# Will this change to a Trainium2 kernel pass its check?

The kernel runs 3 model parts in a row (vitl, musicgen, llama1b) on the 8 cores of one Trainium2 chip. It is written with Tile and Bass and kept as a source tree under src/, which a build step joins into one file. The check builds it, runs it in the instruction-level simulator with the race detector on, and compares the outputs with a reference. The source before the change passes.

## The change

~~~diff
--- a/src/common/exchange.py
+++ b/src/common/exchange.py
@@ -26,6 +26,6 @@
         self._arrives(slot + w.h, inc, out)
     def normed(self, w):
         self.gather_half(4, w, w.yn, w.norm)
-    def result(self, w, out, slot):
-        self.gather_half(slot, w, w.top, out)
+    def result(self, w, rows, out, slot):
+        self.gather_half(slot, w, rows, out)
 
--- a/src/common/mlp.py
+++ b/src/common/mlp.py
@@ -1,13 +1,10 @@
 from src.common.mix import send_tile
 from src.common.ops import group, tile
 def up_half(k, s, w, weight, act):
-    for pair in (0, 1):
-        bank = k.banks.of(w.h, pair, 1)
-        for i in (0, 1):
-            m = 2 * pair + i
-            group(k, s, bank[:, 192 * i : 192 * i + 192], [(weight[:, j, 128 * m : 128 * m + 128], w.hT[:, j, :]) for j in range(8)])
-        for i in (0, 1):
-            act(s, w, 2 * pair + i, bank[:, 192 * i : 192 * i + 192])
+    for m in range(4):
+        bank = k.banks.of(w.h, m // 2, m % 2)[:, 0:192]
+        group(k, s, bank, [(weight[:, j, 128 * m : 128 * m + 128], w.hT[:, j, :]) for j in range(8)])
+        act(s, w, m, bank)
 def down_half(k, s, w, weight):
     for t in (0, 1):
         send_tile(k, s, w, t, [(w.hidT[:, m, tile(t)], weight[:, m, :]) for m in range(4)])
--- a/src/common/owner.py
+++ b/src/common/owner.py
@@ -18,24 +18,22 @@
             if t == 1:
                 s.pe(ins)
     return banks
-def top_part(k, s, w, banks, done):
+def top_part(k, s, top, banks, done):
     nc = k.nc
     for i in (1, 0):
         nc.scalar.wait_ge(*done(i))
-        a = s.act(nc.scalar.activation(out=w.top[:, LR[i]], in_=banks[i], func=F.Copy))
-    s.ends(s.act, w.top)
+        a = s.act(nc.scalar.activation(out=top[:, LR[i]], in_=banks[i], func=F.Copy))
+    s.ends(s.act, top)
     return a
-def own_norm(k, s, w, banks, eps, low, meanwhile):
+def own_norm(k, s, w, out, banks, eps, low):
     nc, m = k.nc, w.moments
     nc.vector.wait_ge(s.pe.sem, s.pe.n)
     stat = s.dve(nc.vector.bn_stats(out=m.raw[0:OWN, 0, :], in_=banks[0]))
     pe, act, dve = s.pe, s.act, s.dve
-    top = top_part(k, s, w, banks, lambda i: (pe.sem, pe.n) if i else (dve.sem, stat))
+    top = top_part(k, s, out, banks, lambda i: (pe.sem, pe.n) if i else (dve.sem, stat))
     nc.vector.wait_ge(act.sem, top - 1)
     s.dve(nc.vector.bn_stats(out=m.raw[0:OWN, 1, :], in_=banks[1]))
     r, b = scales(k, s, m, OWN, eps)
-    if meanwhile is not None:
-        meanwhile(s)
     if w.h:
         nc.scalar.wait_ge(s.pool.sem, b)
         s.act(nc.scalar.activation(out=w.yn[:, LEFT], in_=banks[0], func=F.Identity, bias=m.rs[0:OWN, 1:2], scale=m.rs[0:OWN, 0:1]))
@@ -49,24 +47,23 @@
     s.ends(s.act, w.yn)
     if low:
         nc.vector.wait_ge(act.sem, a)
-        s.dve(nc.vector.tensor_tensor(out=w.low[:, LEFT], in0=banks[0], in1=w.top[:, LEFT], op=A.subtract))
-        s.dve(nc.vector.tensor_tensor(out=w.low[:, RIGHT], in0=banks[1], in1=w.top[:, RIGHT], op=A.subtract))
-def own(k, name, w, residual, eps=None, low=False, meanwhile=None):
+        s.dve(nc.vector.tensor_tensor(out=w.low[:, LEFT], in0=banks[0], in1=out[:, LEFT], op=A.subtract))
+        s.dve(nc.vector.tensor_tensor(out=w.low[:, RIGHT], in0=banks[1], in1=out[:, RIGHT], op=A.subtract))
+def own(k, name, w, residual, eps=None, low=False, out=None):
+    out = w.top if out is None else out
     with k.section(name) as s:
         banks = sum_rows(k, s, w, residual)
         if eps is None:
             pe, n = s.pe, s.pe.n
-            top_part(k, s, w, banks, lambda i: (pe.sem, n))
-            if meanwhile is not None:
-                meanwhile(s)
+            top_part(k, s, out, banks, lambda i: (pe.sem, n))
         else:
-            own_norm(k, s, w, banks, eps, low, meanwhile)
+            own_norm(k, s, w, out, banks, eps, low)
             s.until(s.dve, *w.moments.all())
             s.until(s.pool, *w.moments.all(), k.consts.power)
             s.until(s.act, w.moments.rs)
         for count in (s.act, s.dve):
             s.until(count, k.banks.of(w.h, 0, 0), k.banks.of(w.h, 0, 1))
         s.until(s.pe, *w.recv, k.consts.sel)
-        s.until(s.dve, *([w.low, w.top] if low else []))
-        s.until(s.pe, *k.tensors_of(*(x for pair in residual for x in pair), but=[w.top, w.low] if low else [w.top]))
+        s.until(s.dve, *([w.low, out] if low else []))
+        s.until(s.pe, *k.tensors_of(*(x for pair in residual for x in pair), but=[out, w.low] if low else [out]))
 
--- a/src/musicgen/attn.py
+++ b/src/musicgen/attn.py
@@ -2,11 +2,10 @@
 from src.common.mix import mix_half
 from src.common.project import q_and_k, values
 from src.common.softmax import softmax_half
-def heads(k, p, h, flip=True):
+def heads(k, p, h):
     w = k.half[h]
     with k.section(f"mg_heads{h}") as s:
-        if flip:
-            flip_half(k, s, w)
+        flip_half(k, s, w)
         flipped(k, s, w)
         hT = lambda j: w.hT[:, j, :]
         q_and_k(k, s, w, hT, p.wq, p.wk, p.bias[:, 0:1], p.bias[:, 1:2])
--- a/src/musicgen/cross.py
+++ b/src/musicgen/cross.py
@@ -3,17 +3,19 @@
 from src.common.project import q_and_k
 from src.common.softmax import softmax_half
 from src.musicgen.config import SOURCE
-def rows(k, p, h, flip=True):
-    w, nc = k.half[h], k.nc
-    with k.section(f"mg_cross_rows{h}") as s:
-        if flip:
-            flip_half(k, s, w)
+def query(k, p, h):
+    w = k.half[h]
+    with k.section(f"mg_query{h}") as s:
+        flip_half(k, s, w)
         flipped(k, s, w)
         q_and_k(k, s, w, lambda j: w.hT[:, j, :], p.cq, None, p.cbias[:], None)
-        nc.tensor.wait_ge(s.dve.sem, s.dve.n)
+        s.until(s.pe, p.cq)
+        s.until(s.dve, w.qT, p.cbias, k.banks.of(h, 0, 1))
+def rows(k, p, h):
+    w = k.half[h]
+    with k.section(f"mg_cross_rows{h}") as s:
         softmax_half(k, s, w, lambda t: [(p.kT, SOURCE)])
-        s.until(s.pe, p.cq, p.kT)
-        s.until(s.dve, p.cbias)
+        s.until(s.pe, p.kT)
 def mix(k, p, h):
     w = k.half[h]
     with k.section(f"mg_cross_mix{h}") as s:
--- a/src/musicgen/mlp.py
+++ b/src/musicgen/mlp.py
@@ -1,11 +1,10 @@
 from src.common.flip import flip_half, flipped
 from src.common.mlp import down_half, up_half
 from src.common.ops import F
-def up(k, p, h, flip=True):
+def up(k, p, h):
     w, nc = k.half[h], k.nc
     with k.section(f"mg_up{h}") as s:
-        if flip:
-            flip_half(k, s, w)
+        flip_half(k, s, w)
         flipped(k, s, w)
         def act(s, w, m, bank):
             nc.scalar.wait_ge(s.pe.sem, s.pe.n)
@@ -13,7 +12,7 @@
         up_half(k, s, w, p.up, act)
         s.ends(s.act, w.hidT)
         s.until(s.pe, p.up)
-        s.until(s.act, p.ubias, k.banks.of(h, 0, 1), k.banks.of(h, 1, 1))
+        s.until(s.act, p.ubias, *k.banks.half(h))
 def down(k, p, h):
     w = k.half[h]
     with k.section(f"mg_down{h}") as s:
--- a/src/musicgen/own.py
+++ b/src/musicgen/own.py
@@ -1,11 +1,11 @@
 from src.common.owner import own
 from src.musicgen.config import EPS
-def after_attention(k, p, h, meanwhile=None):
+def after_attention(k, p, h, before):
     w = k.half[h]
-    own(k, f"mg_own{h}", w, [(k.consts.ident[0:24, 0:24], w.top)], EPS, low=True, meanwhile=meanwhile)
-def after_cross(k, p, h, meanwhile=None):
+    own(k, f"mg_own{h}", w, [(k.consts.ident[0:24, 0:24], before)], EPS, low=True)
+def after_cross(k, p, h):
     w, eye = k.half[h], k.consts.ident[0:24, 0:24]
-    own(k, f"mg_own_cross{h}", w, [(eye, w.top), (eye, w.low)], EPS, low=True, meanwhile=meanwhile)
+    own(k, f"mg_own_cross{h}", w, [(eye, w.top), (eye, w.low)], EPS, low=True)
 def result(k, p, h):
     w, eye = k.half[h], k.consts.ident[0:24, 0:24]
     own(k, f"mg_out{h}", w, [(eye, w.top), (eye, w.low)])
--- a/src/musicgen/prepare.py
+++ b/src/musicgen/prepare.py
@@ -21,9 +21,6 @@
     return [([p.wq, p.wk, p.wv], p.vec, "b_a", p.bias, None), ([p.cq], p.vec, "b_c", p.cbias, None)]
 def later_products(p):
     return [([p.up], p.vec, "b_m", p.ubias, None)]
-def heads(k, p):
-    fold.scale(k, "mg_scale_a", [p.wq, p.wk, p.wv], p.vec, "g_a")
-def later(k, p):
-    fold.scale(k, "mg_scale_c", [p.cq], p.vec, "g_c")
-    fold.scale(k, "mg_scale_m", [p.up], p.vec, "g_m")
+def scale(k, p, name, gain):
+    fold.scale(k, f"mg_scale_{name}", [getattr(p, name)], p.vec, gain)
 
--- a/src/schedule.py
+++ b/src/schedule.py
@@ -41,9 +41,8 @@
     first, second = k.half
     x, llama = k.x, l.loads()
     enter(k, v, m, l, llama)
-    for h in (0, 1):
-        vitl_attn.rows(k, v, h)
     for w in k.half:
+        vitl_attn.rows(k, v, w.h)
         vitl_attn.mix(k, v, w.h)
         x.scatter_half(w)
     fold.products(k, "vitl_fold", [vitl_mlp.products(v)], 3)
@@ -56,39 +55,49 @@
         x.normed(w)
     consts.preload(k, F.Sigmoid)
     fold.products(k, "mg_fold", mg_prepare.products(m), 3)
+    k.stream.pump(m.loads()[9:], "mg_load_mlp", behind=[second.norm])
+    vitl_mlp.up(k, v, 0)
+    vitl_mlp.down(k, v, 0)
+    x.scatter_half(first)
     fold.biases(k, "mg_fold_out", mg_prepare.products(m), 3)
-    mg_prepare.source(k, m)
-    k.stream.pump(m.loads()[9:], "mg_load_mlp", behind=[second.norm])
-    for w in k.half:
-        vitl_mlp.up(k, v, w.h)
-        vitl_mlp.down(k, v, w.h)
-        x.scatter_half(w)
-    mg_prepare.heads(k, m)
+    mg_prepare.scale(k, m, "wq", "g_a")
+    vitl_mlp.up(k, v, 1)
+    mg_prepare.scale(k, m, "wk", "g_a")
+    vitl_mlp.down(k, v, 1)
+    x.scatter_half(second)
+    mg_prepare.scale(k, m, "wv", "g_a")
     for w in k.half:
         vitl_own.result(k, v, w.h)
         x.normed(w)
     consts.preload(k, F.Exp)
+    mg_prepare.source(k, m)
+    for w in k.half:
+        x.result(w, v.y[w.h], w.rows, 6)
     k.stream.pump(llama[0:2], "llama_load0", behind=[second.norm])
-    for h in (0, 1):
-        mg_attn.heads(k, m, h)
-        mg_attn.rows(k, m, h)
-    for w in k.half:
-        mg_attn.mix(k, m, w.h)
-        x.scatter_half(w)
-    for w in k.half:
-        x.result(w, w.rows, 6)
+    mg_attn.heads(k, m, 0)
+    mg_attn.rows(k, m, 0)
+    mg_attn.heads(k, m, 1)
+    mg_attn.mix(k, m, 0)
+    x.scatter_half(first)
+    mg_attn.rows(k, m, 1)
     fold.products(k, "mg_fold_m", mg_prepare.later_products(m), 3)
     fold.biases(k, "mg_fold_m_out", mg_prepare.later_products(m), 3)
-    mg_prepare.later(k, m)
+    mg_prepare.scale(k, m, "cq", "g_c")
+    mg_attn.mix(k, m, 1)
+    x.scatter_half(second)
     for w in k.half:
-        mg_own.after_attention(k, m, w.h)
+        mg_own.after_attention(k, m, w.h, v.y[w.h])
         x.normed(w)
     k.stream.pump(llama[2:4], "llama_load2", behind=[second.norm])
-    for h in (0, 1):
-        mg_cross.rows(k, m, h)
-    for w in k.half:
-        mg_cross.mix(k, m, w.h)
-        x.scatter_half(w)
+    mg_cross.query(k, m, 0)
+    mg_cross.rows(k, m, 0)
+    mg_cross.query(k, m, 1)
+    mg_cross.mix(k, m, 0)
+    x.scatter_half(first)
+    mg_cross.rows(k, m, 1)
+    mg_prepare.scale(k, m, "up", "g_m")
+    mg_cross.mix(k, m, 1)
+    x.scatter_half(second)
     store(k, outs[0], 0, first.rows)
     store(k, outs[0], 1, second.rows)
     for w in k.half:
@@ -102,18 +111,18 @@
     mg_mlp.up(k, m, 1)
     l.vec.widen()
     mg_own.result(k, m, 0)
-    x.result(first, first.rows1, 4)
+    x.result(first, first.top, first.rows1, 4)
     mg_mlp.down(k, m, 1)
     x.scatter_half(second)
     consts.preload(k, F.Silu)
+    llama_rows.pick(k, l)
     k.stream.pump(llama[6:12], "llama_load6", behind=[first.rows1])
     llama_rows.flip(k, l)
-    llama_rows.pick(k, l)
     store(k, outs[1], 0, first.rows1)
     llama_rows.scale(k, l)
     llama_gate.gate(k, l)
     mg_own.result(k, m, 1)
-    x.result(second, second.rows1, 4)
+    x.result(second, second.top, second.rows1, 4)
     store(k, outs[1], 1, second.rows1)
     for q in (0, 1):
         llama_down.down(k, l, q)
--- a/src/vitl/mlp.py
+++ b/src/vitl/mlp.py
@@ -10,11 +10,10 @@
         s.dve(k.nc.vector.tensor_scalar(out=p.bgate[:], in0=p.bup[:], scalar1=GATE, scalar2=None, op0=A.mult))
         s.until(s.dve, p.bup, p.bgate)
     fold.scale(k, "vitl_scale", [p.up], p.vec, "g_m")
-def up(k, p, h, flip=True):
+def up(k, p, h):
     w, nc, freed = k.half[h], k.nc, {}
     with k.section(f"vitl_up{h}") as s:
-        if flip:
-            flip_half(k, s, w)
+        flip_half(k, s, w)
         flipped(k, s, w)
         def act(s, w, m, bank):
             gate = p.gate[m % 2]
@@ -22,16 +21,13 @@
             if m >= 2:
                 nc.scalar.wait_ge(s.dve.sem, freed[m - 2])
             n = s.act(nc.scalar.activation(out=gate[:], in_=bank, func=F.Sigmoid, bias=p.bgate[:, m : m + 1], scale=GATE))
-            if m % 2:
-                nc.vector.wait_ge(s.act.sem, n)
-                for i in (m - 1, m):
-                    src = k.banks.of(w.h, m // 2, 1)[:, 192 * (i % 2) : 192 * (i % 2) + 192]
-                    freed[i] = s.dve(nc.vector.scalar_tensor_tensor(out=w.hidT[:, i, :], in0=src, scalar=p.bup[:, i : i + 1], in1=p.gate[i % 2][:], op0=A.add, op1=A.mult))
+            nc.vector.wait_ge(s.act.sem, n)
+            freed[m] = s.dve(nc.vector.scalar_tensor_tensor(out=w.hidT[:, m, :], in0=bank, scalar=p.bup[:, m : m + 1], in1=gate[:], op0=A.add, op1=A.mult))
         up_half(k, s, w, p.up, act)
         s.ends(s.dve, w.hidT)
         s.until(s.pe, p.up)
         s.until(s.act, p.bgate)
-        s.until(s.dve, p.bup, *p.gate, k.banks.of(h, 0, 1), k.banks.of(h, 1, 1))
+        s.until(s.dve, p.bup, *p.gate, *k.banks.half(h))
 def down(k, p, h):
     w = k.half[h]
     with k.section(f"vitl_down{h}") as s:
--- a/src/vitl/own.py
+++ b/src/vitl/own.py
@@ -4,7 +4,7 @@
 def after_attention(k, p, h):
     eye, ones = k.consts.ident[0:24, 0:24], k.consts.ones[:]
     own(k, f"vitl_own{h}", k.half[h], [(eye, p.xown[h]), (ones, p.bo)], EPS, low=True)
-def result(k, p, h, meanwhile=None):
+def result(k, p, h):
     w, eye = k.half[h], k.consts.ident[0:24, 0:24]
-    own(k, f"vitl_out{h}", w, [(eye, w.top), (eye, w.low), (k.consts.ones[:], p.bdown)], NEXT_EPS, meanwhile=meanwhile)
+    own(k, f"vitl_out{h}", w, [(eye, w.top), (eye, w.low), (k.consts.ones[:], p.bdown)], NEXT_EPS, out=p.y[h])
 
--- a/src/vitl/plan.py
+++ b/src/vitl/plan.py
@@ -14,6 +14,7 @@
         self.n = [entry(f"xn{c}", [128, 1024]) for c in range(3)]
         self.hT = entry("xT", [128, 8, 384])
         self.xown = [entry(f"xown{h}", [OWN, 1024]) for h in (0, 1)]
+        self.y = [a.place("vitl_entry", f"vitl_y{h}", [OWN, 1024], BF16, at=2048 * h) for h in (0, 1)]
         self.bo, self.bdown = entry("vitl_bo", [1, 1024]), entry("vitl_bdown", [1, 1024])
         self.gate = [a.place("flipT", f"vitl_gate{t}", [128, 192], F32, at=1536 * t) for t in (0, 1)]
         self.moments = [Moments(k, "vitl_entry", f"mx{c}") for c in range(3)]
~~~

## Review

The diff adds v.y in src/vitl/plan.py, placed in "vitl_entry" at 2048 * h, as a second home for the rows that w.top held. The question for this look is which tiles src/vitl/plan.py places in the same region and at which offsets.

~~~text
$ cat -n src/vitl/plan.py | sed -n '1,40p'
1	from src.common.norm import Moments
2	from src.common.ops import BF16, F32, OWN
3	from src.common.vectors import Columns, Vectors, over_channels
4	class Plan:
5	    def __init__(self, k):
6	        a, ins = k.arena, k.ins
7	        i = self.ins = {n.removeprefix("vitl_"): ins[n] for n in ins if n.startswith("vitl_")}
8	        self.wq, self.wk, self.wv = (a.place(f"vitl_{n}", f"vitl_{n}", [128, 8, 128], BF16) for n in ("wq", "wk", "wv"))
9	        self.wo = a.place("vitl_wo", "vitl_wo", [128, 1024], BF16)
10	        self.up = a.place("vitl_up", "vitl_up", [128, 8, 512], BF16)
11	        self.down = a.place("vitl_down", "vitl_down", [128, 4, 1024], BF16)
12	        entry = lambda name, shape, dtype=BF16: a.place("vitl_entry", name, shape, dtype)
13	        self.x = [entry(f"x{c}", [128, 1024]) for c in range(3)]
14	        self.n = [entry(f"xn{c}", [128, 1024]) for c in range(3)]
15	        self.hT = entry("xT", [128, 8, 384])
16	        self.xown = [entry(f"xown{h}", [OWN, 1024]) for h in (0, 1)]
17	        self.bo, self.bdown = entry("vitl_bo", [1, 1024]), entry("vitl_bdown", [1, 1024])
18	        self.gate = [a.place("flipT", f"vitl_gate{t}", [128, 192], F32, at=1536 * t) for t in (0, 1)]
19	        self.moments = [Moments(k, "vitl_entry", f"mx{c}") for c in range(3)]
20	        c = over_channels
21	        self.first = Vectors(k, "vitl", [("g_a", c(i["g_a"][:])), ("b_a", c(i["b_a"][:]))])
22	        self.vec = Vectors(k, "vitl_m", [("g_m", c(i["g_m"][:])), ("b_m", c(i["b_m"][:]))])
23	        self.cols = Columns(k, "vitl", [(n, i[b][:].unsqueeze(0)) for n, b in (("bq", "b_q"), ("bk", "b_k"), ("bv", "b_v"), ("bup", "b_up"))])
24	        self.bup = a.place("const", "vitl_up_bias", [128, 4], F32)
25	        self.bgate = a.place("const", "vitl_gate_bias", [128, 4], F32)
26	    def loads(self):
27	        i = self.ins
28	        t = lambda n: i[n][:, :].rearrange("(p j) e -> p j e", j=8)
29	        return [(self.wk, t("w_k")), (self.wq, t("w_q")), (self.wv, t("w_v")), (self.wo, i["w_o"][:, :]), (self.up, t("w_up")),
30	                (self.bo, i["b_o"][:].unsqueeze(0)), (self.down, i["w_down"][:, :].rearrange("(m p) e -> p m e", p=128)),
31	                (self.bdown, i["b_down"][:].unsqueeze(0))]
~~~

The plan puts x0..x2 first in vitl_entry through the same place() without at, so y at 0 and 2048 likely lies over x0 and x1, and vitl_gate lies in flipT at 0 and 1536. The question from the place() calls is where the regions are sized and what other tiles name vitl_entry or flipT.

~~~text
$ grep -rnE 'vitl_entry|flipT|def place|def until|def ends|def tensors_of|at=' src
src/vitl/plan.py:12:        entry = lambda name, shape, dtype=BF16: a.place("vitl_entry", name, shape, dtype)
src/vitl/plan.py:18:        self.gate = [a.place("flipT", f"vitl_gate{t}", [128, 192], F32, at=1536 * t) for t in (0, 1)]
src/vitl/plan.py:19:        self.moments = [Moments(k, "vitl_entry", f"mx{c}") for c in range(3)]
src/musicgen/plan.py:12:        self.mem = a.place("vitl_entry", "mem", [128, 768], BF16)
src/musicgen/plan.py:13:        self.memT = a.place("vitl_entry", "memT", [128, 6, 128], BF16)
src/schedule.py:34:    k.flipT = [k.arena.place("flipT", f"flipT{t}", [128, 768], BF16) for t in (0, 1)]
src/common/mix.py:17:                ins = nc.tensor.matmul(bank[r, 0:TILE], lhsT=v[0:n, r], rhs=k.flipT[t][0:n, col : col + TILE], start=i == 0, stop=i == len(vs) - 1)
src/common/mix.py:24:    s.until(s.pe, *b.probs, *k.flipT, w.mixT, wo, k.consts.ident)
src/common/mix.py:36:        return s.act.sem, s.act(nc.scalar.activation(out=k.flipT[t][0:n, 0:cols], in_=bank[0:n, 0:cols], func=F.Copy))
src/common/mix.py:38:    return s.dve.sem, s.dve(nc.vector.tensor_copy(out=k.flipT[t][0:n, 0:cols], in_=bank[0:n, 0:cols]))
src/common/arena.py:19:    "flipT": 2 * 1536,
src/common/arena.py:33:PLAN["vitl_entry"] = PLAN["llama_down"]
src/common/arena.py:41:    def place(self, region, name, shape, dtype, at=None):
src/common/work.py:6:        tiles = lambda region, name: [place(region, f"{name}{2 * h + t}", [TILE, 1024], BF16, at=(2 * h + t) * 2048) for t in (0, 1)]
src/common/work.py:16:        self.probs = [place("probs", f"probs{2 * h + t}", [TILE, 2, 384], BF16, at=(2 * h + t) * 1536) for t in (0, 1)]
src/common/work.py:17:        self.hidT = place("probs", f"hidT{h}", [128, 4, HALF], BF16, at=3072 * h)
src/common/work.py:19:        self.yn = place("send", f"yn{h}", [OWN, 1024], BF16, at=4096 * h)
src/common/core.py:23:    def ends(self, count, *tensors):
src/common/core.py:25:    def until(self, count, *tensors):
src/common/core.py:42:    def tensors_of(self, *views, but=()):
src/common/vectors.py:29:        self.row = k.arena.place("vitl_entry", f"{layer}_row", [1, width], BF16)
src/common/exchange.py:18:            out, rows, remote_sem=self.cc.sems[slot], repeat="R i f -> S (R i) f")
src/common/exchange.py:25:            out[:], rows[:], remote_sem=self.cc.sems[slot + w.h], repeat="R (t i) f -> S (R i) t f", sizes={"t": 2})
src/build.py:181:    def place(name):
src/llama1b/plan.py:8:        pieces = lambda n, shape: [a.place(f"llama_{n}", f"llama_{n}{i}", shape, BF16, at=8192 * i) for i in range(4)]
src/llama1b/plan.py:16:        self.y = [a.place("probs", f"l_y{q}", [12, 1024], BF16, at=0) if q == 0 else hid("y1", [12, 1024]) for q in (0, 1)]
~~~

The diff reorders src/schedule.py, so the question here is the order of sections before the change, in which the hunks are to be set.

~~~text
$ cat -n src/schedule.py | sed -n '1,80p'
1	import concourse.bass as bass
2	from concourse import mybir
3	from src.common import consts, fold
4	from src.common.core import Core
5	from src.common.exchange import Exchange
6	from src.common.ops import BF16, F
7	from src.common.stream import Stream
8	from src.common.work import Half
9	from src.llama1b import down as llama_down
10	from src.llama1b import gate as llama_gate
11	from src.llama1b import rows as llama_rows
12	from src.llama1b.plan import Plan as LlamaPlan
13	from src.musicgen import attn as mg_attn
14	from src.musicgen import cross as mg_cross
15	from src.musicgen import mlp as mg_mlp
16	from src.musicgen import own as mg_own
17	from src.musicgen import prepare as mg_prepare
18	from src.musicgen.plan import Plan as MgPlan
19	from src.vitl import attn as vitl_attn
20	from src.vitl import enter as vitl_enter
21	from src.vitl import mlp as vitl_mlp
22	from src.vitl import own as vitl_own
23	from src.vitl.plan import Plan as VitlPlan
24	E = mybir.EngineType
25	def store(k, out, h, rows):
26	    for t in (0, 1):
27	        at = 96 * (2 * h + t)
28	        k.nc.sync.dma_start(out=out[at : at + 96, :], in_=rows[:, t, :])
29	def run(tc, ins, outs):
30	    k = Core(tc, ins, outs)
31	    k.ds = bass.ds
32	    k.stream = Stream(k)
33	    k.half = [Half(k, h) for h in (0, 1)]
34	    k.flipT = [k.arena.place("flipT", f"flipT{t}", [128, 768], BF16) for t in (0, 1)]
35	    v, m, l = VitlPlan(k), MgPlan(k), LlamaPlan(k)
36	    k.x = Exchange(k, [t for w in k.half for t in (*w.recv, w.norm, w.rows, w.rows1)])
37	    with tc.manual_schedule(engines={E.Activation, E.DVE, E.Pool, E.SP}):
38	        stages(k, v, m, l, outs)
39	    k.x.close()
40	def stages(k, v, m, l, outs):
41	    first, second = k.half
42	    x, llama = k.x, l.loads()
43	    enter(k, v, m, l, llama)
44	    for h in (0, 1):
45	        vitl_attn.rows(k, v, h)
46	    for w in k.half:
47	        vitl_attn.mix(k, v, w.h)
48	        x.scatter_half(w)
49	    fold.products(k, "vitl_fold", [vitl_mlp.products(v)], 3)
50	    v.vec.widen()
51	    m.vec.widen()
52	    fold.biases(k, "vitl_fold_out", [vitl_mlp.products(v)], 3)
53	    vitl_mlp.prepare(k, v)
54	    for w in k.half:
55	        vitl_own.after_attention(k, v, w.h)
56	        x.normed(w)
57	    consts.preload(k, F.Sigmoid)
58	    fold.products(k, "mg_fold", mg_prepare.products(m), 3)
59	    fold.biases(k, "mg_fold_out", mg_prepare.products(m), 3)
60	    mg_prepare.source(k, m)
61	    k.stream.pump(m.loads()[9:], "mg_load_mlp", behind=[second.norm])
62	    for w in k.half:
63	        vitl_mlp.up(k, v, w.h)
64	        vitl_mlp.down(k, v, w.h)
65	        x.scatter_half(w)
66	    mg_prepare.heads(k, m)
67	    for w in k.half:
68	        vitl_own.result(k, v, w.h)
69	        x.normed(w)
70	    consts.preload(k, F.Exp)
71	    k.stream.pump(llama[0:2], "llama_load0", behind=[second.norm])
72	    for h in (0, 1):
73	        mg_attn.heads(k, m, h)
74	        mg_attn.rows(k, m, h)
75	    for w in k.half:
76	        mg_attn.mix(k, m, w.h)
77	        x.scatter_half(w)
78	    for w in k.half:
79	        x.result(w, w.rows, 6)
80	    fold.products(k, "mg_fold_m", mg_prepare.later_products(m), 3)
~~~

The grep showed vitl_entry also holding mem, memT and the _row tiles, with the region set equal to llama_down at src/common/arena.py:33. The place() calls that carry at= are in the list too. The question is how place() treats at, overlap and the cursor, and how large the regions are.

~~~text
$ cat -n src/common/arena.py | sed -n '1,70p'
1	from src.common.ops import BF16, F32
2	SIZE = {BF16: 2, F32: 4}
3	BASE, END = 16512, 229344
4	KB = 1024
5	WEIGHTS = {
6	    "vitl_wq": 2 * KB, "vitl_wk": 2 * KB, "vitl_wv": 2 * KB, "vitl_wo": 2 * KB,
7	    "vitl_up": 8 * KB, "vitl_down": 8 * KB,
8	    "mg_wq": 2 * KB, "mg_wk": 2 * KB, "mg_wv": 2 * KB, "mg_wo": 2 * KB,
9	    "mg_cq": 2 * KB, "mg_ck": 1536, "mg_cv": 1536, "mg_co": 2 * KB,
10	    "mg_up": 8 * KB, "mg_down": 8 * KB,
11	    "llama_gate": 32 * KB, "llama_up": 32 * KB, "llama_down": 32 * KB,
12	}
13	WORK = {
14	    "norm": 4 * 2 * KB,
15	    "hT": 2 * 3 * KB,
16	    "send": 4 * 2 * KB,
17	    "recv": 4 * 2 * KB,
18	    "probs": 4 * 1536,
19	    "flipT": 2 * 1536,
20	    "heads": 3840,
21	    "own": 4 * 2 * KB,
22	    "const": 4 * KB,
23	}
24	def _ends(start, sizes):
25	    out = {}
26	    for name, size in sizes.items():
27	        out[name] = (start, start + size)
28	        start += size
29	    return out, start
30	PLAN, _w = _ends(0, WEIGHTS)
31	_work, _top = _ends(_w, WORK)
32	PLAN |= _work
33	PLAN["vitl_entry"] = PLAN["llama_down"]
34	PLAN["vitl_rows"] = (PLAN["llama_down"][0] + 6 * KB, PLAN["llama_down"][0] + 14 * KB)
35	PLAN["mg_rows"] = (PLAN["mg_wq"][0], PLAN["mg_wo"][1])
36	PLAN["llama_hid"] = (PLAN["vitl_up"][0], PLAN["vitl_down"][1])
37	assert BASE + _top <= END, BASE + _top - END
38	class Arena:
39	    def __init__(self, nc):
40	        self.nc, self.used = nc, {}
41	    def place(self, region, name, shape, dtype, at=None):
42	        lo, hi = PLAN[region]
43	        size = SIZE[dtype]
44	        for n in shape[1:]:
45	            size *= n
46	        if at is None:
47	            at = self.used.get(region, 0)
48	            self.used[region] = at + (size + 31) // 32 * 32
49	        assert lo + at + size <= hi, (region, name, at, size, hi - lo)
50	        return self.nc.alloc_sbuf_tensor_at(name, list(shape), dtype, offset=BASE + lo + at)
~~~

The printed src/schedule.py:40-80 shows the old section order with both vitl_attn.rows before the mixes. The diff leans on section and on until, ends and tensors_of, which the grep puts in src/common/core.py:23-42. The question is what these set at the end of a section.

~~~text
$ cat -n src/common/core.py | sed -n '1,75p'
1	from concourse import mybir
2	from src.common.arena import Arena
3	from src.common.banks import Banks
4	ENGINES = ("pe", "act", "dve", "pool", "sp")
5	SETS = 8
6	class Count:
7	    def __init__(self, sem):
8	        self.sem, self.n = sem, 0
9	    def __call__(self, ins, by=1):
10	        ins.then_inc(self.sem, by)
11	        self.n += by
12	        return self.n
13	class Section:
14	    def __init__(self, core, name):
15	        self.core, self.name, self.done, self.last = core, name, {}, []
16	        turn = core.turn % SETS
17	        core.turn += 1
18	        self.counts = self.pe, self.act, self.dve, self.pool, self.sp = [Count(s) for s in core.sets[turn]]
19	    def __enter__(self):
20	        self.guard = self.core.tc.tile_critical(name=self.name, done=self.done)
21	        self.guard.__enter__()
22	        return self
23	    def ends(self, count, *tensors):
24	        self.done.setdefault((count.sem, count.n), []).extend(t[:] for t in tensors)
25	    def until(self, count, *tensors):
26	        self.last.append((count, tensors))
27	    def rest(self, *tensors):
28	        self.last += [(count, tensors) for count in self.counts]
29	    def __exit__(self, *exc):
30	        for count, tensors in [*self.last, *((count, ()) for count in self.counts)]:
31	            if count.n:
32	                self.done.setdefault((count.sem, count.n), []).extend(t[:] for t in tensors)
33	        return self.guard.__exit__(*exc)
34	class Core:
35	    def __init__(self, tc, ins, outs):
36	        self.tc, self.nc, self.ins, self.outs = tc, tc.nc, ins, outs
37	        self.arena, self.banks = Arena(tc.nc), Banks(tc.nc)
38	        self.sets = [[tc.alloc_semaphore(f"s{i}_{e}") for e in ENGINES] for i in range(SETS)]
39	        self.turn = 0
40	    def section(self, name):
41	        return Section(self, name)
42	    def tensors_of(self, *views, but=()):
43	        found = {v.tensor.name: v.tensor for v in (x[:] for x in views)}
44	        for t in but:
45	            found.pop(t[:].tensor.name, None)
46	        return list(found.values())
~~~

The same grep puts the uses of k.flipT in src/common/mix.py:17 to 38, and the diff interleaves mix of one half with heads and rows of the other. The question is which banks, tiles and waits mix, send_tile and flip there use.

~~~text
$ cat -n src/common/mix.py | sed -n '1,75p'
1	from src.common.banks import b16
2	from src.common.ops import A, F, LEFT, RIGHT, TILE, tile
3	from src.common.warm import MIX, warm
4	def mix_half(k, s, w, values, wo, bias):
5	    nc, b = k.nc, w
6	    flipped, mixed = {}, {}
7	    for t in (0, 1):
8	        flipped[t] = flip_rows(k, s, w, t, values(t))
9	    warm(k, s, k.banks.of(w.h, 0, 1), MIX[w.h])
10	    for t in (0, 1):
11	        nc.tensor.wait_ge(*flipped[t])
12	        bank, vs = k.banks.of(w.h, t, 1), values(t)
13	        for head in (0, 1):
14	            r = slice(64 * head, 64 * head + 64)
15	            for i, (v, n) in enumerate(vs):
16	                col = (head * len(vs) + i) * TILE
17	                ins = nc.tensor.matmul(bank[r, 0:TILE], lhsT=v[0:n, r], rhs=k.flipT[t][0:n, col : col + TILE], start=i == 0, stop=i == len(vs) - 1)
18	        m = s.pe(ins)
19	        nc.vector.wait_ge(s.pe.sem, m)
20	        mixed[t] = s.dve(nc.vector.tensor_scalar(out=w.mixT[:, tile(t)], in0=bank[:, 0:TILE], scalar1=bias, scalar2=None, op0=A.add))
21	    for t in (0, 1):
22	        nc.tensor.wait_ge(s.dve.sem, mixed[t])
23	        send_tile(k, s, w, t, [(w.mixT[:, tile(t)], wo[:])])
24	    s.until(s.pe, *b.probs, *k.flipT, w.mixT, wo, k.consts.ident)
25	    s.until(s.dve, *k.tensors_of(bias))
26	def flip_rows(k, s, w, t, vs):
27	    nc, b = k.nc, w
28	    bank, n = b16(k.banks.of(w.h, t, 0)), vs[0][1]
29	    for head in (0, 1):
30	        for i in range(len(vs)):
31	            col = (head * len(vs) + i) * TILE
32	            ins = nc.tensor.transpose(bank[0:n, col : col + TILE], b.probs[t][:, head, n * i : n * i + n], k.consts.ident[0:TILE, 0:TILE])
33	    p, cols = s.pe(ins), 2 * len(vs) * TILE
34	    if t == 0:
35	        nc.scalar.wait_ge(s.pe.sem, p)
36	        return s.act.sem, s.act(nc.scalar.activation(out=k.flipT[t][0:n, 0:cols], in_=bank[0:n, 0:cols], func=F.Copy))
37	    nc.vector.wait_ge(s.pe.sem, p)
38	    return s.dve.sem, s.dve(nc.vector.tensor_copy(out=k.flipT[t][0:n, 0:cols], in_=bank[0:n, 0:cols]))
39	def send_tile(k, s, w, t, pairs):
40	    nc = k.nc
41	    left, right = k.banks.of(w.h, t, 0), k.banks.of(w.h, t, 1)
42	    for bank, cols in ((left, LEFT), (right, RIGHT)):
43	        for i, (lhsT, rhs) in enumerate(pairs):
44	            ins = nc.tensor.matmul(bank[0:TILE, :], lhsT=lhsT, rhs=rhs[:, cols], start=i == 0, stop=i == len(pairs) - 1)
45	        n = s.pe(ins)
46	    nc.scalar.wait_ge(s.pe.sem, n - 1)
47	    s.act(nc.scalar.activation(out=w.send[t][:, LEFT], in_=left[0:TILE, :], func=F.Copy))
48	    nc.vector.wait_ge(s.pe.sem, n)
49	    s.dve(nc.vector.tensor_copy(out=w.send[t][:, RIGHT], in_=right[0:TILE, :]))
50	    s.ends(s.act, w.send[t], left)
51	    s.ends(s.dve, w.send[t], right)
~~~

The arena shows place() with at= leaves the cursor alone, so y is 0 to 4096 over x0 and x1, clear of vitl_rows at 6144; the done map holds releases by count; send_tile uses both banks of each tile. The diff moves mg_fold_out behind up and down of half 0 and widens up to the banks of(h, t, 0). The question is who uses of().

~~~text
$ grep -rnE 'banks|\b(bank|def) .*(return|of|half|acc)\b' src
src/vitl/mlp.py:28:                    src = k.banks.of(w.h, m // 2, 1)[:, 192 * (i % 2) : 192 * (i % 2) + 192]
src/vitl/mlp.py:34:        s.until(s.dve, p.bup, *p.gate, k.banks.of(h, 0, 1), k.banks.of(h, 1, 1))
src/vitl/enter.py:1:from src.common.banks import b16
src/vitl/enter.py:39:            warm(k, s, k.banks[2 * c], WARM[c])
src/vitl/enter.py:40:            lo, hi = (b16(k.banks[2 * c + i]) for i in (0, 1))
src/vitl/enter.py:53:        s.until(s.dve, p.hT, p.first.wide, *k.banks.t[0:6:2])
src/vitl/enter.py:54:        s.until(s.act, p.hT, p.first.wide, *k.banks.t[1:6:2])
src/vitl/enter.py:60:            warm(k, s, k.banks.of(h, 0, 1), HEADS_WARM)
src/vitl/enter.py:64:        s.until(s.dve, w.qT, w.kT, p.cols.wide, k.banks.of(h, 0, 1))
src/vitl/enter.py:65:        s.until(s.act, w.v, k.banks.of(h, 1, 1))
src/musicgen/mlp.py:16:        s.until(s.act, p.ubias, k.banks.of(h, 0, 1), k.banks.of(h, 1, 1))
src/musicgen/attn.py:15:        s.until(s.dve, w.qT, w.kT, p.bias, k.banks.of(h, 0, 1))
src/musicgen/attn.py:16:        s.until(s.act, w.v, k.banks.of(h, 1, 1))
src/musicgen/prepare.py:1:from src.common.banks import b16
src/musicgen/prepare.py:5:    nc, bank = k.nc, k.banks[3]
src/common/flip.py:1:from src.common.banks import b16
src/common/flip.py:4:def flip_half(k, s, w):
src/common/flip.py:6:    warm(k, s, k.banks.of(w.h, 0, 0), FLIP[w.h])
src/common/flip.py:8:        bank = b16(k.banks.of(w.h, t, 0))
src/common/flip.py:20:    s.ends(s.dve, w.hT, k.banks.of(w.h, 0, 0))
src/common/flip.py:21:    s.ends(s.act, w.hT, k.banks.of(w.h, 1, 0))
src/common/mix.py:1:from src.common.banks import b16
src/common/mix.py:4:def mix_half(k, s, w, values, wo, bias):
src/common/mix.py:9:    warm(k, s, k.banks.of(w.h, 0, 1), MIX[w.h])
src/common/mix.py:12:        bank, vs = k.banks.of(w.h, t, 1), values(t)
src/common/mix.py:28:    bank, n = b16(k.banks.of(w.h, t, 0)), vs[0][1]
src/common/mix.py:41:    left, right = k.banks.of(w.h, t, 0), k.banks.of(w.h, t, 1)
src/common/owner.py:8:    banks = [k.banks.of(w.h, 0, i)[0:OWN, :] for i in (0, 1)]
src/common/owner.py:9:    for bank, cols in zip(banks, LR):
src/common/owner.py:13:        warm(k, s, k.banks.of(w.h, 1, 0), OWN_WARM[w.h])
src/common/owner.py:14:        s.until(s.pe, k.banks.of(w.h, 1, 0))
src/common/owner.py:16:        for bank, cols in zip(banks, LR):
src/common/owner.py:20:    return banks
src/common/owner.py:21:def top_part(k, s, w, banks, done):
src/common/owner.py:25:        a = s.act(nc.scalar.activation(out=w.top[:, LR[i]], in_=banks[i], func=F.Copy))
src/common/owner.py:28:def own_norm(k, s, w, banks, eps, low, meanwhile):
src/common/owner.py:31:    stat = s.dve(nc.vector.bn_stats(out=m.raw[0:OWN, 0, :], in_=banks[0]))
src/common/owner.py:33:    top = top_part(k, s, w, banks, lambda i: (pe.sem, pe.n) if i else (dve.sem, stat))
src/common/owner.py:35:    s.dve(nc.vector.bn_stats(out=m.raw[0:OWN, 1, :], in_=banks[1]))
src/common/owner.py:41:        s.act(nc.scalar.activation(out=w.yn[:, LEFT], in_=banks[0], func=F.Identity, bias=m.rs[0:OWN, 1:2], scale=m.rs[0:OWN, 0:1]))
(86 lines in all)
~~~

The diff puts up and down of half 0, among others, between fold.products and fold.biases and splits fold.scale by weight. The question is where products leaves its sums and which bank the argument 3 names.

~~~text
$ cat -n src/common/fold.py | sed -n '1,60p'
1	from src.common.ops import A, group
2	def products(k, name, parts, bank):
3	    bank = k.banks[bank]
4	    with k.section(name) as s:
5	        col = 0
6	        for weights, vec, bias, out, more in parts:
7	            for w in weights:
8	                for m in range(w.shape[2] // 128):
9	                    group(k, s, bank[:, col : col + 1], [(w[:, j, 128 * m : 128 * m + 128], vec.bf16(bias)[:, j : j + 1]) for j in range(8)])
10	                    col += 1
11	            s.until(s.pe, *weights, vec.raw)
12	        s.until(s.pe, bank)
13	def biases(k, name, parts, bank):
14	    nc, bank, col = k.nc, k.banks[bank], 0
15	    with k.section(name) as s:
16	        for weights, vec, bias, out, more in parts:
17	            src = bank[:, col : col + out.shape[1]]
18	            col += out.shape[1]
19	            if more is None:
20	                s.dve(nc.vector.tensor_copy(out=out[:], in_=src))
21	            else:
22	                s.dve(nc.vector.tensor_tensor(out=out[:], in0=src, in1=more, op=A.add))
23	                s.until(s.dve, *k.tensors_of(more))
24	            s.ends(s.dve, out)
25	        s.until(s.dve, bank)
26	def scale(k, name, weights, vec, gain):
27	    with k.section(name) as s:
28	        for w in weights:
29	            for j in range(8):
30	                s.dve(k.nc.vector.tensor_scalar(out=w[:, j, :], in0=w[:, j, :], scalar1=vec[gain][:, j : j + 1], scalar2=None, op0=A.mult))
31	            s.ends(s.dve, w)
32	        s.until(s.dve, vec.wide)
~~~

The fold lines show products leaving its columns in k.banks[3] and biases reading that bank in a later section, while src/common/mix.py:41 and src/common/mlp.py in the diff write the banks of half 0 in between. The bank list did not show the mapping. The question is which indexes k.banks.of(0, t, i) gives.

~~~text
$ cat -n src/common/banks.py | sed -n '1,25p'
1	from src.common.ops import BF16, F32
2	class Banks:
3	    def __init__(self, nc):
4	        self.t = [nc.alloc_psum_tensor(f"bank{i}", [128, 512], F32) for i in range(8)]
5	    def of(self, half, tile, i):
6	        return self.t[4 * half + 2 * tile + i]
7	    def half(self, half):
8	        return self.t[4 * half : 4 * half + 4]
9	    def __getitem__(self, i):
10	        return self.t[i]
11	def b16(bank):
12	    return bank[:].bitcast(BF16)
~~~

Bank index is 4*half + 2*tile + i, so of(0,1,1) is bank 3, the bank mg_fold fills; src/common/mix.py:41-44 for t=1 writes it before mg_fold_out. Open hazards: the order of gathers and slot semaphores (result now early in slot 6), section semaphore reuse, early releases of flip's banks. The question is who increments and waits on the slots in src/common/exchange.py.

~~~text
$ cat -n src/common/exchange.py | sed -n '1,50p'
1	GROUP = [list(range(8))]
2	SLOTS = 8
3	class Exchange:
4	    def __init__(self, core, outs):
5	        self.core = core
6	        self.guard = core.tc.collective(replica_groups=GROUP, sems=SLOTS, shared_outs=[o[:] for o in outs])
7	        self.cc = self.guard.__enter__()
8	    def close(self):
9	        self.guard.__exit__(None, None, None)
10	    def _arrives(self, slot, inc, out):
11	        self.cc.wait_inc(self.cc.sems[slot], inc, acquire=[out[:]])
12	    def scatter(self, slot, part, out, rows=12):
13	        inc = self.cc.remote_dma_broadcast_einops(
14	            out[:], part[:], remote_sem=self.cc.sems[slot], rearrange="R (S i) f -> S (R i) f", sizes={"i": rows})
15	        self._arrives(slot, inc, out)
16	    def gather(self, slot, rows, out):
17	        inc = self.cc.remote_dma_broadcast_einops(
18	            out, rows, remote_sem=self.cc.sems[slot], repeat="R i f -> S (R i) f")
19	        self._arrives(slot, inc, out)
20	    def scatter_half(self, w):
21	        for t in (0, 1):
22	            self.scatter(2 * w.h + t, w.send[t], w.recv[t])
23	    def gather_half(self, slot, w, rows, out):
24	        inc = self.cc.remote_dma_broadcast_einops(
25	            out[:], rows[:], remote_sem=self.cc.sems[slot + w.h], repeat="R (t i) f -> S (R i) t f", sizes={"t": 2})
26	        self._arrives(slot + w.h, inc, out)
27	    def normed(self, w):
28	        self.gather_half(4, w, w.yn, w.norm)
29	    def result(self, w, out, slot):
30	        self.gather_half(slot, w, w.top, out)
~~~

The printed src/common/core.py:20 hands tile_critical a done map, filled by lines 24 and 30-32, in which flip's bank(h,0,0) and the up section's later release of it would both stand. The question is where the library defines tile_critical and done.

~~~text
$ grep -rnE 'def tile_critical|def manual_schedule|done\b.*(dict|release|sem|count)' lib/concourse
(library or docs, not printed)
~~~

The exchange shows half h on slot+h, so result in slot 6 keeps slots 6 and 7, apart from normed in 4 and 5; the local waiter is not named there. The grep pointed to lib/concourse/tile_rust.pyi:849 to 854 for tile_critical and done. The question is what done promises for a tensor listed at two counts.

~~~text
$ cat -n lib/concourse/tile_rust.pyi | sed -n '845,915p'
(library or docs, not printed)
~~~

The stub gives done as a map from (semaphore, count) to access patterns and says nothing on a tensor listed at two counts, so that hazard stays open. Work on bank 3: 4*0 + 2*1 + 1 = 3, written by down of half 0 between mg_fold and mg_fold_out. The question is whether the check reports these biases as wrong values.

## Verdict

1. The change moves mg_fold_out behind vitl_mlp.up(0) and vitl_mlp.down(0), interleaves halves, adds v.y, and puts the MLP groups in four banks per half.
2. Before, src/schedule.py:58-59 ran fold.products and fold.biases back to back on bank 3.
3. src/common/fold.py:3-12 leaves the column sums in k.banks[3], and src/common/banks.py:6 gives of(0,1,1) = 4*0+2*1+1 = 3. In the diff up_half writes that bank for m=3 (columns 0:192), and send_tile writes it for t=1 (src/common/mix.py:41-44). fold.py:17-22 then copies MLP sums into p.bias and p.cbias. The accesses are ordered by section and stay within one tensor, so likely neither a race report nor a bad read results.
4. The mg_fold_m pair stays adjacent in the diff.
5. v.y takes bytes 0 to 4096 of vitl_entry, over x0 and x1; vitl_rows begins at 6144 (src/common/arena.py:34), so y and those rows do not meet. Later loads over y: open.
6. The result into w.rows keeps slots 6 and 7, those into rows1 use slots 4 and 5 (src/common/exchange.py:25-30); the full list of slot users was not read: open.
7. Flip's early release of bank(h,0,0) and bank(h,1,0) beside up's later one, reuse of the 8 semaphore sets, and pick before the pump stay open. Step 3 weighs most.

Forecast: wrong values.

## The check

~~~text
tile_stack_vitl_musicgen_llama1b.py: 38 modules, 1213 lines
Relative error of output 0 in the simulator: 3.859e-03
Relative error of output 1 in the simulator: 7.490e-01
Relative error of output 2 in the simulator: 7.593e-01
E   AssertionError: relative error 7.489710e-01 > 2e-2 in output 1
E   assert 0.7489710437097482 < 0.02
1 failed
~~~

## Finding the cause

The check gave wrong values: 7.490e-01 in output 1 and 7.593e-01 in output 2, while output 0 is at 3.859e-03. That fits a fault in the MusicGen layer's inputs rather than in the ViT-L layer. The question is whether lines 56 to 90 of the changed src/schedule.py leave a second bank 3 overlap beside mg_fold.

~~~text
$ cat -n src/schedule.py | sed -n '52,112p'
52	    vitl_mlp.prepare(k, v)
53	    for w in k.half:
54	        vitl_own.after_attention(k, v, w.h)
55	        x.normed(w)
56	    consts.preload(k, F.Sigmoid)
57	    fold.products(k, "mg_fold", mg_prepare.products(m), 3)
58	    k.stream.pump(m.loads()[9:], "mg_load_mlp", behind=[second.norm])
59	    vitl_mlp.up(k, v, 0)
60	    vitl_mlp.down(k, v, 0)
61	    x.scatter_half(first)
62	    fold.biases(k, "mg_fold_out", mg_prepare.products(m), 3)
63	    mg_prepare.scale(k, m, "wq", "g_a")
64	    vitl_mlp.up(k, v, 1)
65	    mg_prepare.scale(k, m, "wk", "g_a")
66	    vitl_mlp.down(k, v, 1)
67	    x.scatter_half(second)
68	    mg_prepare.scale(k, m, "wv", "g_a")
69	    for w in k.half:
70	        vitl_own.result(k, v, w.h)
71	        x.normed(w)
72	    consts.preload(k, F.Exp)
73	    mg_prepare.source(k, m)
74	    for w in k.half:
75	        x.result(w, v.y[w.h], w.rows, 6)
76	    k.stream.pump(llama[0:2], "llama_load0", behind=[second.norm])
77	    mg_attn.heads(k, m, 0)
78	    mg_attn.rows(k, m, 0)
79	    mg_attn.heads(k, m, 1)
80	    mg_attn.mix(k, m, 0)
81	    x.scatter_half(first)
82	    mg_attn.rows(k, m, 1)
83	    fold.products(k, "mg_fold_m", mg_prepare.later_products(m), 3)
84	    fold.biases(k, "mg_fold_m_out", mg_prepare.later_products(m), 3)
85	    mg_prepare.scale(k, m, "cq", "g_c")
86	    mg_attn.mix(k, m, 1)
87	    x.scatter_half(second)
88	    for w in k.half:
89	        mg_own.after_attention(k, m, w.h, v.y[w.h])
90	        x.normed(w)
91	    k.stream.pump(llama[2:4], "llama_load2", behind=[second.norm])
92	    mg_cross.query(k, m, 0)
93	    mg_cross.rows(k, m, 0)
94	    mg_cross.query(k, m, 1)
95	    mg_cross.mix(k, m, 0)
96	    x.scatter_half(first)
97	    mg_cross.rows(k, m, 1)
98	    mg_prepare.scale(k, m, "up", "g_m")
99	    mg_cross.mix(k, m, 1)
100	    x.scatter_half(second)
101	    store(k, outs[0], 0, first.rows)
102	    store(k, outs[0], 1, second.rows)
103	    for w in k.half:
104	        mg_own.after_cross(k, m, w.h)
105	        x.normed(w)
106	    consts.preload(k, F.Gelu_apprx_tanh)
107	    k.stream.pump(llama[4:6], "llama_load4", behind=[second.norm])
108	    mg_mlp.up(k, m, 0)
109	    mg_mlp.down(k, m, 0)
110	    x.scatter_half(first)
111	    mg_mlp.up(k, m, 1)
112	    l.vec.widen()
~~~

The changed lines show bank 3 refilled between src/schedule.py:57 and 62, while the later mg_fold_m pair at 83 and 84 stands together with no section between. The question for this run is whether putting mg_fold_out back beside its products brings outputs 1 and 2 within the bound.

The message names output 1 with a relative error of 7.490e-01. At src/schedule.py:57 fold.products leaves the products of the MusicGen weights with the b_a and b_c vectors in k.banks[3]. The change put vitl_mlp.up and vitl_mlp.down of half 0 (lines 59 and 60) before fold.biases at line 62, which reads bank 3. Half 0, tile 1, index 1 is bank 4*0+2*1+1 = 3 in src/common/banks.py:6. The new up_half writes its m=3 group there, and send_tile for t=1 writes the right half of its sums there (src/common/mix.py:41-44). So the copy into p.bias and p.cbias at src/common/fold.py:20 takes MLP sums. The check reported wrong values and no race. The moved mg_fold_out line set it off.

~~~diff
--- a/src/schedule.py
+++ b/src/schedule.py
@@ -55,11 +55,11 @@
         x.normed(w)
     consts.preload(k, F.Sigmoid)
     fold.products(k, "mg_fold", mg_prepare.products(m), 3)
+    fold.biases(k, "mg_fold_out", mg_prepare.products(m), 3)
     k.stream.pump(m.loads()[9:], "mg_load_mlp", behind=[second.norm])
     vitl_mlp.up(k, v, 0)
     vitl_mlp.down(k, v, 0)
     x.scatter_half(first)
-    fold.biases(k, "mg_fold_out", mg_prepare.products(m), 3)
     mg_prepare.scale(k, m, "wq", "g_a")
     vitl_mlp.up(k, v, 1)
     mg_prepare.scale(k, m, "wk", "g_a")
~~~

The check likely passes: p.bias and p.cbias get the sums of mg_fold before half 0 writes bank 3, outputs 1 and 2 likely fall below 2e-2, and output 0 likely stays near 3.859e-03. A second fault hidden behind the wrong biases is less likely but not excluded.

~~~text
tile_stack_vitl_musicgen_llama1b.py: 38 modules, 1213 lines
Relative error of output 0 in the simulator: 3.859e-03
Relative error of output 1 in the simulator: 5.946e-03
Relative error of output 2 in the simulator: 6.979e-03
1 passed
~~~

The fix was run again with one part left out at a time (lines of the changed kernel):
- src/schedule.py:58: needed; without it: E   concourse.bass_interp.WorkerFailure: Worker process crashed during simulation: 2 (exit code 1), 3 (exit code 1), 4 (exit code 1), 5 (exit code 1), 8 (exit code 1)
- src/schedule.py:62: needed; without it: E   AssertionError: relative error 7.489710e-01 > 2e-2 in output 1

## Why

In the changed src/schedule.py, fold.products at line 57 leaves its products in k.banks[3], and fold.biases at line 62 reads that bank. Between them stand vitl_mlp.up and vitl_mlp.down of half 0. By src/common/banks.py:6, of(0, 1, 1) is bank 3; up_half writes it for m=3, and send_tile for t=1. So p.bias and p.cbias receive MLP sums, and output 1 failed at 7.490e-01. With mg_fold_out directly behind mg_fold, the check passed with output 1 at 5.946e-03; with the later call kept as well, it failed again at 7.490e-01. The runs do not isolate up's overwrite from down's. For mg_fold, the versions that copied bank 3 after half 0's MLP sections failed, and those whose only copy stood directly behind the fill passed.

Read before the verdict: src/vitl/plan.py:1-40, src/schedule.py:1-80, src/common/arena.py:1-70, src/common/core.py:1-75, src/common/mix.py:1-75, src/common/fold.py:1-60, src/common/banks.py:1-25, src/common/exchange.py:1-50, lib/concourse/tile_rust.pyi:845-915.
